# Will this change to a Trainium2 kernel pass its check?

The kernel runs 3 model parts in a row (granite350, mixerl, yuan) on the 8 cores of one Trainium2 chip. It is written with Tile and Bass and kept as a source tree under src/, which a build step joins into one file. The check builds it, runs it in the instruction-level simulator with the race detector on, and compares the outputs with a reference. The source before the change passes.

## The change

~~~diff
--- a/src/order.py
+++ b/src/order.py
@@ -1,36 +1,36 @@
 ORDER = [
-    ("consts",), ("squares", 0), ("scales", 0), ("prepare",), ("turn", 0, 0), ("squares", 1), ("turn", 1, 1), ("project", 0), ("rotate", 0),
-    ("scales", 1), ("squares", 2), ("split", 0), ("squares", 3), ("project", 1), ("rotate", 1), ("turn", 2, 0), ("split", 1), ("others",),
-    ("scales", 2), ("peak", 0, 0), ("row", 0), ("turn", 3, 1), ("peak", 1, 0), ("project", 2), ("rotate", 2), ("row", 1), ("scales", 3),
-    ("score", 0, 0), ("value", 0, 0), ("norm", 0), ("split", 2), ("squares", 4), ("project", 3), ("rotate", 3), ("scales", 4), ("mix", 0),
-    ("peak", 2, 0), ("turn", 4, 0), ("score", 1, 0), ("value", 1, 0), ("send", 0), ("squares", 5), ("norm", 1), ("peak", 2, 1), ("mix", 1),
-    ("split", 3), ("send", 1), ("scales", 5), ("row", 2), ("project", 4), ("rotate", 4), ("score", 2, 0), ("score", 2, 1), ("value", 2, 0),
-    ("value", 2, 1), ("turn", 5, 1), ("norm", 2), ("peak", 3, 0), ("mix", 2), ("split", 4), ("resid", 0), ("peak", 3, 1), ("project", 5),
-    ("rotate", 5), ("row", 3), ("clear", 0), ("send", 2), ("rturn", 0), ("resid", 1), ("turn", 6, 0), ("peak", 4, 0), ("score", 3, 0),
-    ("score", 3, 1), ("value", 3, 0), ("value", 3, 1), ("squares", 6), ("peak", 4, 1), ("split", 5), ("rturn", 1), ("peak", 4, 2), ("resid", 2),
-    ("peak", 4, 3), ("squares", 7), ("scales", 6), ("norm", 3), ("project", 6), ("rotate", 6), ("rturn", 2), ("row", 4), ("mix", 3), ("gscale", 0),
-    ("gate", 0), ("hid", 0), ("peak", 5, 0), ("score", 4, 0), ("score", 4, 1), ("value", 4, 0), ("score", 4, 2), ("value", 4, 1), ("value", 4, 2),
-    ("send", 3), ("hturn", 0), ("scales", 7), ("peak", 5, 1), ("norm", 4), ("turn", 7, 1), ("down", 0), ("dsend", 0), ("peak", 5, 2), ("split", 6),
-    ("mix", 4), ("gscale", 1), ("gate", 1), ("hid", 1), ("peak", 5, 3), ("project", 7), ("rotate", 7), ("hturn", 1), ("row", 5), ("gscale", 2),
-    ("gate", 2), ("hid", 2), ("peak", 6, 0), ("split", 7), ("down", 1), ("dsend", 1), ("peak", 6, 1), ("send", 4), ("hturn", 2), ("peak", 6, 2),
-    ("clear", 1), ("diag", 0), ("fold", 0, 0, 0), ("fold", 0, 1, 0), ("down", 2), ("dsend", 2), ("peak", 6, 3), ("score", 5, 0), ("score", 5, 1),
-    ("value", 5, 0), ("score", 5, 2), ("value", 5, 1), ("value", 5, 2), ("norm", 5), ("clear", 2), ("clear", 3), ("add", 0), ("mstat", 0),
-    ("fold", 1, 0, 0), ("fold", 1, 1, 0), ("row", 6), ("resid", 3), ("peak", 7, 0), ("rturn", 3), ("add", 1), ("mstat", 1), ("peak", 7, 1),
-    ("resid", 4), ("mix", 5), ("peak", 7, 2), ("add", 2), ("mstat", 2), ("peak", 7, 3), ("fold", 2, 0, 0), ("fold", 2, 1, 0), ("rturn", 4),
-    ("row", 7), ("mvec",), ("gscale", 3), ("gate", 3), ("hid", 3), ("send", 5), ("score", 6, 0), ("score", 6, 1), ("value", 6, 0), ("score", 6, 2),
-    ("value", 6, 1), ("score", 6, 3), ("value", 6, 2), ("value", 6, 3), ("mcenter", 0), ("mscale", 0), ("mcenter", 1), ("mscale", 1), ("mcenter", 2),
-    ("mscale", 2), ("norm", 6), ("fold", 3, 0, 0), ("fold", 3, 1, 0), ("hturn", 3), ("mup", 0), ("mup", 1), ("mup", 2), ("down", 3), ("dsend", 3),
-    ("mix", 6), ("mdn",), ("mout",), ("resid", 5), ("gscale", 4), ("gate", 4), ("hid", 4), ("send", 6), ("fold", 4, 0, 0), ("fold", 4, 1, 0),
-    ("rturn", 5), ("score", 7, 0), ("score", 7, 1), ("value", 7, 0), ("score", 7, 2), ("value", 7, 1), ("score", 7, 3), ("value", 7, 2),
-    ("value", 7, 3), ("hturn", 4), ("fold", 5, 0, 0), ("fold", 5, 1, 0), ("norm", 7), ("down", 4), ("dsend", 4), ("add", 3), ("mix", 7), ("mprep", 0), ("mprep", 1), ("mprep", 2), ("mprep", 3),
-    ("gscale", 5), ("gate", 5), ("hid", 5), ("resid", 6), ("fold", 6, 0, 0), ("fold", 6, 1, 0), ("rturn", 6), ("hturn", 5), ("fold", 7, 0, 0),
-    ("fold", 7, 1, 0), ("send", 7), ("add", 4), ("mdev",), ("mcup", 0), ("mcup", 1), ("mrow",), ("mcor", 0), ("mcup", 2), ("mcor", 1), ("mcup", 3),
-    ("mcor", 2), ("mcor", 3), ("mcdn", 0), ("mcdn", 1), ("resid", 7), ("mcdn", 2), ("mbias",), ("madd", 0), ("rturn", 7), ("gscale", 6), ("gate", 6),
-    ("hid", 6), ("madd", 1), ("mhand", 0), ("mhand", 1), ("home", 0), ("down", 5), ("dsend", 5), ("hturn", 6), ("madd", 2), ("down", 6), ("dsend", 6),
-    ("gscale", 7), ("gate", 7), ("hid", 7), ("hturn", 7), ("down", 7), ("dsend", 7), ("home", 1), ("yscale",), ("ygate", 0), ("yrow",), ("yact", 0),
-    ("ygate", 1), ("yact", 1), ("yhid", 0), ("ygate", 2), ("yact", 2), ("yhid", 1), ("ygate", 3), ("yact", 3), ("yhid", 2), ("ygate", 4), ("yact", 4),
-    ("yhid", 3), ("ygate", 5), ("yact", 5), ("yhid", 4), ("yhid", 5), ("ydn", 0, 0), ("add", 5), ("ydn", 0, 1), ("add", 6), ("ydn", 1, 0), ("add", 7),
-    ("home", 2), ("yadd", 0, 0), ("ydn", 1, 1), ("show", 0), ("show", 1), ("show", 2), ("yadd", 0, 1), ("yadd", 1, 0), ("show", 3), ("yadd", 1, 1),
-    ("show", 4),
+    ("consts",), ("turn", 0, 0), ("squares", 0), ("scales", 0), ("clear", 0), ("clear", 1), ("clear", 2), ("prepare",), ("turn", 1, 1), ("clear", 3),
+    ("project", 0), ("squares", 1), ("turn", 2, 0), ("scales", 1), ("squares", 2), ("project", 1), ("rotate", 0), ("squares", 3), ("scales", 2),
+    ("project", 2), ("rotate", 1), ("split", 0), ("scales", 3), ("split", 1), ("rotate", 2), ("peak", 0, 0), ("split", 2), ("row", 0), ("peak", 1, 0),
+    ("turn", 3, 1), ("score", 0, 0), ("row", 1), ("peak", 2, 0), ("peak", 2, 1), ("others",), ("value", 0, 0), ("score", 1, 0), ("norm", 0),
+    ("row", 2), ("mix", 0), ("value", 1, 0), ("score", 2, 0), ("norm", 1), ("send", 0), ("score", 2, 1), ("mix", 1), ("value", 2, 0), ("value", 2, 1),
+    ("project", 3), ("norm", 2), ("send", 1), ("squares", 4), ("mix", 2), ("rotate", 3), ("turn", 4, 0), ("split", 3), ("scales", 4), ("turn", 5, 1),
+    ("send", 2), ("resid", 0), ("project", 4), ("rturn", 0), ("resid", 1), ("mvec",), ("rotate", 4), ("rturn", 1), ("squares", 5), ("turn", 6, 0),
+    ("resid", 2), ("scales", 5), ("peak", 3, 0), ("project", 5), ("rturn", 2), ("rotate", 5), ("gate", 0), ("squares", 6), ("scales", 6),
+    ("gscale", 0), ("split", 4), ("gscale", 1), ("gate", 1), ("hid", 0), ("split", 5), ("gscale", 2), ("hturn", 0), ("gate", 2), ("hid", 1),
+    ("squares", 7), ("down", 0), ("hid", 2), ("scales", 7), ("hturn", 1), ("project", 6), ("dsend", 0), ("down", 1), ("rotate", 6), ("hturn", 2),
+    ("down", 2), ("dsend", 1), ("split", 6), ("turn", 7, 1), ("dsend", 2), ("peak", 3, 1), ("add", 0), ("project", 7), ("row", 3), ("rotate", 7),
+    ("peak", 4, 0), ("add", 1), ("split", 7), ("mstat", 0), ("mstat", 1), ("score", 3, 0), ("peak", 4, 1), ("mprep", 0), ("mprep", 1), ("add", 2),
+    ("mstat", 2), ("fold", 0, 0, 0), ("value", 3, 0), ("score", 3, 1), ("mprep", 2), ("home", 0), ("mcenter", 0), ("value", 3, 1), ("mcenter", 1),
+    ("mscale", 0), ("mprep", 3), ("mscale", 1), ("norm", 3), ("fold", 0, 1, 0), ("mup", 0), ("diag", 1), ("mup", 1), ("mcenter", 2), ("mix", 3),
+    ("peak", 4, 2), ("mscale", 2), ("peak", 4, 3), ("send", 3), ("fold", 1, 0, 1), ("mup", 2), ("row", 4), ("peak", 5, 0), ("peak", 5, 1), ("mdn",),
+    ("score", 4, 0), ("score", 4, 1), ("score", 4, 2), ("value", 4, 0), ("resid", 3), ("value", 4, 1), ("value", 4, 2), ("norm", 4), ("mout",),
+    ("peak", 5, 2), ("peak", 5, 3), ("rturn", 3), ("mix", 4), ("fold", 1, 1, 1), ("send", 4), ("diag", 2), ("row", 5), ("peak", 6, 0), ("peak", 6, 1),
+    ("score", 5, 0), ("score", 5, 1), ("score", 5, 2), ("peak", 6, 2), ("value", 5, 0), ("peak", 6, 3), ("value", 5, 1), ("fold", 2, 0, 1),
+    ("value", 5, 2), ("row", 6), ("gscale", 3), ("norm", 5), ("peak", 7, 0), ("gate", 3), ("fold", 2, 1, 0), ("mdev",), ("mix", 5), ("score", 6, 0),
+    ("mcup", 0), ("hid", 3), ("send", 5), ("fold", 3, 0, 0), ("mcup", 1), ("mrow",), ("mbias",), ("mcup", 2), ("fold", 3, 1, 0), ("diag", 4),
+    ("mcor", 0), ("mcor", 1), ("mcup", 3), ("hturn", 3), ("value", 6, 0), ("mcor", 2), ("peak", 7, 1), ("mcor", 3), ("down", 3), ("mcdn", 0),
+    ("dsend", 3), ("mcdn", 1), ("mcdn", 2), ("resid", 4), ("resid", 5), ("score", 6, 1), ("madd", 0), ("add", 3), ("mhand", 0), ("rturn", 4),
+    ("rturn", 5), ("value", 6, 1), ("score", 6, 2), ("madd", 1), ("score", 6, 3), ("peak", 7, 2), ("mhand", 1), ("value", 6, 2), ("value", 6, 3),
+    ("norm", 6), ("peak", 7, 3), ("fold", 4, 0, 1), ("mix", 6), ("madd", 2), ("send", 6), ("row", 7), ("gscale", 4), ("gscale", 5), ("fold", 4, 1, 1),
+    ("gate", 4), ("hid", 4), ("fold", 5, 0, 0), ("gate", 5), ("fold", 5, 1, 0), ("diag", 6), ("hturn", 4), ("hid", 5), ("score", 7, 0),
+    ("score", 7, 1), ("down", 4), ("dsend", 4), ("resid", 6), ("hturn", 5), ("value", 7, 0), ("value", 7, 1), ("score", 7, 2), ("score", 7, 3),
+    ("down", 5), ("rturn", 6), ("value", 7, 2), ("dsend", 5), ("value", 7, 3), ("norm", 7), ("fold", 6, 0, 1), ("mix", 7), ("send", 7), ("yscale",),
+    ("add", 4), ("fold", 6, 1, 0), ("diag", 7), ("home", 1), ("gscale", 6), ("fold", 7, 0, 1), ("gate", 6), ("fold", 7, 1, 0), ("hid", 6),
+    ("ygate", 0), ("yrow",), ("ygate", 1), ("yact", 0), ("yact", 1), ("yhid", 0), ("ygate", 2), ("yact", 2), ("yhid", 1), ("ygate", 3), ("yact", 3),
+    ("yhid", 2), ("ygate", 4), ("yact", 4), ("yhid", 3), ("ygate", 5), ("yact", 5), ("yhid", 4), ("yhid", 5), ("hturn", 6), ("ydn", 0, 0),
+    ("ydn", 0, 1), ("ydn", 1, 0), ("yadd", 0, 0), ("ydn", 1, 1), ("yadd", 0, 1), ("add", 5), ("down", 6), ("yadd", 1, 0), ("dsend", 6), ("resid", 7),
+    ("rturn", 7), ("yadd", 1, 1), ("add", 6), ("gate", 7), ("gscale", 7), ("hid", 7), ("hturn", 7), ("down", 7), ("dsend", 7), ("add", 7),
+    ("home", 2), ("show", 0), ("show", 1), ("show", 2), ("show", 3), ("show", 4),
 ]
 
~~~

## Review

The change replaces the whole ORDER list in src/order.py. Which files make up src/, and which of them are therefore candidates for the code that consumes ORDER?

~~~text
$ wc -l src/*
    1 src/NAME
  206 src/build.py
   69 src/common/arena.py
    7 src/common/banks.py
   14 src/common/columns.py
   29 src/common/consts.py
   13 src/common/exchange.py
   22 src/common/home.py
    7 src/common/isa.py
   20 src/common/kit.py
   44 src/common/parts.py
   19 src/common/pe.py
   20 src/common/rms.py
   11 src/common/stream.py
   14 src/common/swiglu.py
  105 src/granite350/attend.py
    7 src/granite350/config.py
   63 src/granite350/ffn.py
   12 src/granite350/finish.py
   72 src/granite350/front.py
   48 src/granite350/output.py
   41 src/granite350/plan.py
   27 src/granite350/prepare.py
   16 src/granite350/scales.py
   21 src/main.py
  101 src/mixerl/channels.py
    2 src/mixerl/config.py
   28 src/mixerl/finish.py
   32 src/mixerl/norm.py
   14 src/mixerl/plan.py
   14 src/mixerl/prepare.py
   63 src/mixerl/tokens.py
   35 src/order.py
   32 src/outputs.py
   28 src/schedule.py
    5 src/yuan/config.py
   31 src/yuan/down.py
   45 src/yuan/fold.py
   64 src/yuan/gate.py
   17 src/yuan/plan.py
 1419 total
~~~

The listing gave 1419 lines in total, with src/schedule.py at 28 lines and src/main.py at 21. How does src/schedule.py turn ORDER into calls, and does it impose any check on the order?

~~~text
$ cat -n src/schedule.py | sed -n '1,28p'
1	from src import order, outputs
2	from src.common import consts, stream
3	from src.granite350 import attend, ffn, finish as granite_finish, front, output, plan as granite_plan, prepare, scales
4	from src.mixerl import channels, finish as mixer_finish, norm, plan as mixer_plan, prepare as mixer_prepare, tokens
5	from src.yuan import down, fold, gate, plan as yuan_plan
6	STEPS = {
7	    "consts": consts.emit, "clear": consts.clear, "home": outputs.send, "show": outputs.show,
8	    "prepare": prepare.fold, "others": prepare.others, "squares": scales.squares, "scales": scales.scales,
9	    "turn": front.turn, "project": front.project, "rotate": front.rotate, "split": front.split,
10	    "peak": attend.peak, "row": attend.row, "score": attend.score, "value": attend.value, "norm": attend.norm, "mix": attend.mix,
11	    "send": output.send_mix, "resid": output.residual, "rturn": output.turn,
12	    "gscale": ffn.scales, "gate": ffn.gate, "hid": ffn.hidden, "hturn": ffn.turn, "down": ffn.down, "dsend": ffn.send_parts, "add": granite_finish.add,
13	    "mvec": mixer_prepare.spread, "mstat": norm.stats, "mcenter": norm.center, "mscale": norm.scale, "mup": tokens.up, "mdn": tokens.down,
14	    "mout": tokens.hand_out, "mprep": channels.prepare, "mdev": channels.deviations, "mrow": channels.rows, "mcup": channels.up, "mcor": channels.correct,
15	    "mbias": channels.add_bias, "mcdn": channels.down,
16	    "madd": mixer_finish.add, "mhand": mixer_finish.hand_over,
17	    "diag": fold.diagonals, "fold": fold.fold, "yscale": gate.scales, "yrow": gate.rows, "ygate": gate.gate, "yact": gate.activate, "yhid": gate.hidden,
18	    "ydn": down.down, "yadd": down.add,
19	}
20	def run(k):
21	    for load in granite_plan.loads(k):
22	        stream.issue(k, load)
23	    stream.trickle(k, mixer_plan.loads(k) + yuan_plan.loads(k), 500)
24	    left = {"free": tuple((b, (k.pe, 0)) for b in range(8))}
25	    left["junk"], left["rotation"] = (k.act, 0), (k.dve, 0)
26	    at = (0, 0, 0, 0)
27	    for what, *args in order.ORDER:
28	        at = STEPS[what](k, *args, at, left)
~~~

The listing named src/common/arena.py with 69 lines as a likely place of memory placement. How does src/common/arena.py place tiles, and does the placement depend on the order of the steps?

~~~text
$ cat -n src/common/arena.py | sed -n '1,69p'
1	from types import SimpleNamespace
2	from src.common.isa import BANK, BF, F32, P
3	CONSTS = {
4	    "ident": ((128,), BF), "mask": ((128,), BF), "mask_t": ((2, 128), BF), "ones": ((128,), F32), "neg": ((128,), F32),
5	    "half": ((8,), F32), "onesb": ((128,), BF), "negb": ((128,), BF), "rows": ((128,), BF), "cols": ((45,), F32), "colb": ((16,), BF),
6	}
7	GRANITE_W = {"g_wo": ((8, 128), BF), "g_wgu": ((8, 512), BF), "g_wd": ((2, 1024), BF)}
8	MIXER_W = {"m_wtu": ((3, 512), BF), "m_wtd": ((4, 384), BF), "m_wup": ((8, 512), BF), "m_wdn": ((4, 1024), BF), "m_row": ((3, 128), BF), "m_vec": ((3, 128), BF)}
9	YUAN_W = {"y_w": ((8, 1376), BF), "y_wd": ((6, 2048), BF), "y_stage": ((3, 1376), BF), "y_fold": ((2, 344), F32), "y_dg": ((2, 128), BF)}
10	KEPT = {
11	    "m_bs": ((3, 6), F32), "m_bg": ((3, 8, 6), F32), "g_yall0": ((3, 1024), BF), "g_yall1": ((2, 1024), BF), "g_yall2": ((3, 1024), BF), "m_yall": ((3, 1024), BF),
12	    "g_y": ((8, 128), BF), "m_y": ((3, 128), BF), "g_part": ((3, 1024), BF), "g_parts": ((3, 8, 128), BF),
13	}
14	GRANITE_FRONT = {
15	    "g_x": ((8, 1024), BF), "g_wqkv": ((8, 256), BF), "g_gain": ((8,), BF), "g_ga": ((8,), F32), "g_cs": ((8, 2, 32), BF), "g_rstd": ((8,), F32), "g_xt": ((3, 8, 128), BF), "g_ss": ((8,), F32), "g_csr": ((3, 2, 32), F32), "g_t1": ((3, 2, 32), F32), "g_t2": ((3, 2, 32), F32),
16	    "g_qk": ((3, 192), BF), "g_q": ((8, 2, 128), BF), "g_k": ((1024,), BF), "g_v": ((8, 66), BF), "g_nmx": ((2, 2), F32),
17	    "g_nm": ((2,), BF), "g_p": ((8, 2, 128), BF), "g_rs": ((2,), F32), "g_mixn": ((128,), BF),
18	}
19	GRANITE_FFN = {
20	    "g_xs": ((8, 128), BF), "g_mix": ((8, 128), BF), "g_mixg": ((3, 8, 128), BF), "g_x1n": ((8, 128), F32), "g_x1b": ((2, 128), BF),
21	    "g_junk1": ((8, 128), BF), "g_x1": ((8, 65), F32), "g_x1g": ((3, 8, 65), F32), "g_hr": ((8,), F32), "g_cc": ((8,), F32),
22	    "g_th": ((256,), F32), "g_tmp": ((256,), F32), "g_hid": ((2, 256), BF), "g_hidt": ((2, 128), BF),
23	}
24	JUNK = {"y_w": YUAN_W["y_w"], "g_junk": ((1024,), BF)}
25	MIXER = {
26	    "m_h2g": ((8, 210), F32), "m_h": ((3, 128), F32), "m_hb": ((3, 128), BF), "m_u": ((4, 128), BF), "m_mv": ((3, 2), F32), "m_rs": ((3,), F32), "m_sh": ((3,), F32),
27	    "m_x2": ((3, 128), F32), "m_xb": ((3, 128), BF), "m_h2t": ((210,), F32), "m_hid": ((4, 384), BF), "m_srow": ((512,), BF), "m_bcol": ((4,), F32),
28	    "m_rh": ((2, 3), BF), "m_nm": ((3,), BF), "m_nrow": ((384,), BF), "m_rows": ((384,), F32), "m_junk": ((2, 128), BF), "y_t": ((130,), F32), "y_g": ((8, 130), F32),
29	    "m_parts": ((3, 8, 128), BF),
30	}
31	MIXER_PART = {"m_part": ((3, 1024), BF)}
32	MIXER_PRE = {"m_h2g": MIXER["m_h2g"], "m_pre": ((2, 384), F32)}
33	YUAN = {
34	    "y_hr": ((2,), F32), "y_r": ((2,), F32), "y_rh": ((2, 2), BF), "y_rows": ((256,), F32), "y_gh": ((3, 256), F32), "y_th": ((3, 256), F32),
35	    "y_hid": ((6, 256), BF),
36	}
37	YUAN_PARTS = {"y_part": ((4, 1024), BF), "y_parts": ((4, 8, 128), BF)}
38	YUAN_OUT = {"y_yall0": ((2, 8, 128), BF), "y_yall1": ((2, 8, 128), BF), "y_y": ((2, 2, 128), BF)}
39	LAYOUT = [
40	    ("consts", CONSTS, None), ("granite_w", GRANITE_W, None), ("mixer_w", MIXER_W, None), ("yuan_w", YUAN_W, None), ("kept", KEPT, None),
41	    ("junk", JUNK, "yuan_w"), ("front", GRANITE_FRONT, None), ("ffn", GRANITE_FFN, None), ("mixer", MIXER, "front"), ("mixer_part", MIXER_PART, "front"), ("mixer_pre", MIXER_PRE, "front"), ("yuan", {**MIXER, **YUAN}, "front"), ("yuan_out", YUAN_OUT, "front"),
42	    ("yuan_parts", YUAN_PARTS, "mixer_w"),
43	]
44	SIZE = {BF: 2, F32: 4}
45	def bytes_of(shape, dtype):
46	    n = SIZE[dtype]
47	    for d in shape:
48	        n *= d
49	    return (n + 31) // 32 * 32
50	def offsets():
51	    base, end, out = {}, 0, {}
52	    for region, tensors, on in LAYOUT:
53	        at = base[region] = end if on is None else base[on]
54	        for name, (shape, dtype) in tensors.items():
55	            out[name] = at
56	            at += bytes_of(shape, dtype)
57	        end = max(end, at)
58	    return out, end
59	def slab_of(nc):
60	    return nc.sbuf_tensor("slab", [P, offsets()[1] // 4], F32)
61	def open_slab(nc):
62	    table, size = offsets()
63	    start = nc.sbuf_base - size
64	    assert start % 32 == 0
65	    return SimpleNamespace(
66	        **{name: nc.alloc_sbuf_tensor_at(name, [P, *shape], dtype, offset=start + table[name])
67	           for name, (shape, dtype) in {name: x for _, tensors, _ in LAYOUT for name, x in tensors.items()}.items()})
68	def open_banks(nc):
69	    return [nc.alloc_psum_tensor(f"bank{i}", [P, BANK], F32) for i in range(8)]
~~~

src/schedule.py lines 27 to 28 call each step in ORDER with a chained at and left and check nothing about the order; src/common/arena.py lines 40 to 43 overlay mixer, mixer_part, mixer_pre, yuan and yuan_out on front, yuan_parts on mixer_w, g_junk on yuan_w. The overlays make the front tiles the first hazard: a mixer tile written before the last read of g_x, g_wqkv, g_xt or g_qk. Which front steps read and write those tiles, and on which engines?

~~~text
$ cat -n src/granite350/front.py | sed -n '1,72p'
1	from src.common import banks, pe as group
2	from src.common.isa import A, BF, F, P
3	SLOTS = 3
4	def turn(k, t, on_act, at, left):
5	    nc, m, s = k.nc, k.t, t % SLOTS
6	    pe, act, dve, pool = at
7	    bank = left["front", t] = banks.take(k, left)
8	    b, to = k.banks[bank][:].bitcast(BF), m.g_xt[:, s].rearrange("p c n -> p (c n)")
9	    nc.tensor.wait_ge(*left["ident"])
10	    nc.tensor.wait_ge(k.load[f"x{t}"], 16)
11	    group.turn(nc, b, [m.g_x[:, t, c::8] for c in range(8)], m.ident).then_inc(k.pe, 1)
12	    if not on_act:
13	        nc.vector.wait_ge(k.pe, pe + 1)
14	        nc.vector.tensor_copy(to, b).then_inc(k.dve, 1)
15	        left["x turned", t] = (k.dve, dve + 1)
16	        return pe + 1, act, dve + 1, pool
17	    nc.scalar.wait_ge(k.pe, pe + 1)
18	    nc.scalar.copy(to, b).then_inc(k.act, 1)
19	    left["x turned", t] = (k.act, act + 1)
20	    return pe + 1, act + 1, dve, pool
21	def project(k, t, at, left):
22	    nc, m, s = k.nc, k.t, t % SLOTS
23	    pe, act, dve, pool = at
24	    qkv = k.banks[left["front", t]][:, 0:256]
25	    rstd = m.g_rstd[:, t : t + 1]
26	    nc.tensor.wait_ge(*left["x turned", t])
27	    for folded in left["w_qkv"]:
28	        nc.tensor.wait_ge(*folded)
29	    group.product(nc, qkv, [(m.g_xt[:, s, c], m.g_wqkv[:, c]) for c in range(8)]).then_inc(k.pe, 1)
30	    nc.gpsimd.wait_ge(*left["rstd", t])
31	    if t >= SLOTS:
32	        nc.gpsimd.wait_ge(*left["bank read", t - SLOTS])
33	    nc.gpsimd.wait_ge(k.load["cs0" if t < 3 else "cs1"], 32)
34	    nc.gpsimd.tensor_scalar(out=m.g_csr[:, s], in0=m.g_cs[:, t], scalar1=rstd, scalar2=None, op0=A.mult).then_inc(k.pool, 1)
35	    left["projected", t], left["scaled tables", t] = (k.pe, pe + 1), (k.pool, pool + 1)
36	    return pe + 1, act, dve, pool + 1
37	def rotate(k, t, at, left):
38	    nc, m, s = k.nc, k.t, t % SLOTS
39	    pe, act, dve, pool = at
40	    qkv = k.banks[left["front", t]][:, 0:256]
41	    nc.vector.wait_ge(*left["scaled tables", t])
42	    nc.vector.wait_ge(*left["projected", t])
43	    z = qkv[:, 0:192].rearrange("p (h s n) -> p h s n", h=3, s=2)
44	    cos = m.g_csr[:, s, 0:1].unsqueeze(1).broadcast_to([P, 3, 2, 32])
45	    nc.vector.wait_ge(*left["rotation"])
46	    nc.vector.tensor_tensor(out=m.g_t1[:], in0=z, in1=cos, op=A.mult).then_inc(k.dve, 1)
47	    sin = m.g_csr[:, s, 1:2].broadcast_to([P, 3, 32])
48	    for half in range(2):
49	        nc.vector.scalar_tensor_tensor(out=m.g_t2[:, :, half], in0=z[:, :, 1 - half], scalar=2.0 * half - 1.0, in1=sin, op0=A.mult, op1=A.mult).then_inc(k.dve, 1)
50	    nc.vector.wait_ge(k.dve, dve + 3)
51	    nc.vector.tensor_tensor(out=m.g_qk[:, s].rearrange("p (h s n) -> p h s n", h=3, s=2), in0=m.g_t1[:], in1=m.g_t2[:], op=A.add).then_inc(k.dve, 1)
52	    left["bank read", t] = (k.dve, dve + 3)
53	    left["rotated", t] = left["rotation"] = (k.dve, dve + 4)
54	    return pe, act, dve + 4, pool
55	def split(k, t, at, left):
56	    nc, m, s = k.nc, k.t, t % SLOTS
57	    pe, act, dve, pool = at
58	    b = k.banks[left["front", t]]
59	    bank = b[:].bitcast(BF)
60	    nc.scalar.wait_ge(*left["rstd", t])
61	    nc.scalar.wait_ge(*left["bank read", t])
62	    nc.scalar.activation(out=m.g_v[:, t, 0:64], in_=b[:, 192:256], func=F.Copy, scale=m.g_rstd[:, t : t + 1]).then_inc(k.act, 1)
63	    nc.tensor.wait_ge(*left["rotated", t])
64	    nc.tensor.wait_ge(k.act, act + 1)
65	    group.turn(nc, bank, [m.g_qk[:, s, h * 64 : h * 64 + 64] for h in range(3)], m.ident).then_inc(k.pe, 1)
66	    nc.scalar.wait_ge(k.pe, pe + 1)
67	    nc.scalar.copy(m.g_q[0:64, t].rearrange("p h n -> p (h n)"), bank[0:64, 0:256]).then_inc(k.act, 1)
68	    nc.scalar.copy(m.g_k[0:64, t * P : t * P + P], bank[0:64, 256:384]).then_inc(k.act, 1)
69	    left["v", t] = (k.act, act + 1)
70	    left["qk", t] = (k.act, act + 3)
71	    banks.give(left, left["front", t], left["qk", t])
72	    return pe + 1, act + 3, dve, pool
~~~

src/granite350/front.py lines 31 to 32 have project wait on the bank read three turns back and lines 11 to 16 leave g_xt to the tensor order; line 7 takes a bank through banks.take, from src/common/banks.py. What does it do when no bank is free, and which engine waits?

~~~text
$ cat -n src/common/banks.py | sed -n '1,7p'
1	def take(k, left):
2	    (bank, ready), *rest = left["free"]
3	    left["free"] = tuple(rest)
4	    k.nc.tensor.wait_ge(*ready)
5	    return bank
6	def give(left, bank, ready):
7	    left["free"] += ((bank, ready),)
~~~

src/granite350/ffn.py holds gscale, gate, hid, hturn, down and dsend, which the change interleaves differently, for example gscale 1 before gate 1 and hid 0. Which tiles and semaphores do these steps share across turns?

~~~text
$ cat -n src/granite350/ffn.py | sed -n '1,63p'
1	from src.common import banks, exchange, parts, pe as group, rms, swiglu
2	from src.common.isa import BF, P
3	from src.granite350.config import EPS, HIDDEN, SLOTS, TILES
4	def scales(k, t, at, left):
5	    m, s = k.t, t % SLOTS
6	    landed = (k.x1_in[s], exchange.PIECE * (t // SLOTS + 1))
7	    at = rms.gate_scales(k, at, m.g_x1g[:, s, :, 64:65].rearrange("p r o -> p (r o)"), m.g_hr[:, t : t + 1], m.g_cc[:, t : t + 1], EPS, landed)
8	    left["scales read", t] = (k.dve, at[2])
9	    left["gate scales", t] = at[3]
10	    return at
11	def gate(k, t, at, left):
12	    nc, m, s = k.nc, k.t, t % SLOTS
13	    pe, act, dve, pool = at
14	    x = [m.g_x1g[:, s, r, 0:64].bitcast(BF) for r in range(8)]
15	    nc.tensor.wait_ge(k.load["w_gu"], 32)
16	    nc.tensor.wait_ge(k.x1_in[s], exchange.PIECE * (t // SLOTS + 1))
17	    pair = left["gate banks", t] = [None, None]
18	    for half, c in enumerate((0, HIDDEN)):
19	        bank = pair[half] = banks.take(k, left)
20	        group.product(nc, k.banks[bank][:, 0:HIDDEN], [(x[r], m.g_wgu[:, r, c : c + HIDDEN]) for r in range(8)]).then_inc(k.pe, 1)
21	    left["gates", t] = pe
22	    left["x1 read", t] = (k.pe, pe + 2)
23	    return pe + 2, act, dve, pool
24	def hidden(k, t, at, left):
25	    m, pe, pool = k.t, left["gates", t], left["gate scales", t]
26	    if t > 0:
27	        k.nc.scalar.wait_ge(*left["hidden", t - 1])
28	    g, u = (k.banks[b][:, 0:HIDDEN] for b in left["gate banks", t])
29	    at = swiglu.activate(k, at, g, u, m.g_hr[:, t : t + 1], m.g_cc[:, t : t + 1], m.g_th[:], m.g_tmp[:], m.g_hid[:, t % 2], (pool - 1, pool, pe + 1, pe + 2))
30	    left["hidden", t] = (k.dve, at[2])
31	    for bank, ready in zip(left["gate banks", t], (at[2] - 1, at[2])):
32	        banks.give(left, bank, (k.dve, ready))
33	    return at
34	def turn(k, t, at, left):
35	    nc, m = k.nc, k.t
36	    pe, act, dve, pool = at
37	    bank = banks.take(k, left)
38	    b = k.banks[bank][:].bitcast(BF)[:, 0:HIDDEN]
39	    nc.tensor.wait_ge(*left["hidden", t])
40	    group.turn(nc, b, [m.g_hid[:, t % 2, j * P : j * P + P] for j in range(2)], m.ident).then_inc(k.pe, 1)
41	    nc.scalar.wait_ge(k.pe, pe + 1)
42	    nc.scalar.copy(m.g_hidt[:].rearrange("p j n -> p (j n)"), b).then_inc(k.act, 1)
43	    left["turned", t] = (k.act, act + 1)
44	    banks.give(left, bank, left["turned", t])
45	    return pe + 1, act + 1, dve, pool
46	def down(k, t, at, left):
47	    nc, m = k.nc, k.t
48	    pe, act, dve, pool = at
49	    nc.tensor.wait_ge(k.load["w_d"], 16)
50	    nc.tensor.wait_ge(*left["turned", t])
51	    pair = left["down banks", t] = [None, None]
52	    for half in range(2):
53	        b = pair[half] = banks.take(k, left)
54	        group.product(nc, k.banks[b][:], [(m.g_hidt[:, j], m.g_wd[:, j, half * 512 : half * 512 + 512]) for j in range(2)]).then_inc(k.pe, 1)
55	    left["down", t] = pe + 2
56	    return pe + 2, act, dve, pool
57	def send_parts(k, t, at, left):
58	    at = parts.spread(k, "g", t, at, left["down banks", t], left, left["down", t])
59	    if t + SLOTS < TILES:
60	        k.nc.gpsimd.wait_ge(*left["x1 read", t])
61	        k.nc.gpsimd.wait_ge(*left["scales read", t])
62	        exchange.credit(k, k.x1_ok[t % SLOTS])
63	    return at
~~~

src/granite350/output.py holds send, resid and rturn; src/common/arena.py gives three slots each to g_mixg in line 20 and to g_x1g in line 21. What orders a send against the earlier read of its slot?

~~~text
$ cat -n src/granite350/output.py | sed -n '1,48p'
1	from src.common import banks, columns, exchange, pe as group
2	from src.common.isa import A, BF, F, P
3	from src.granite350.config import RESIDUAL, SLOTS, TILES
4	def send_mix(k, t, at, left):
5	    nc, m, s = k.nc, k.t, t % SLOTS
6	    nc.gpsimd.wait_ge(*left["mix", t])
7	    if t >= SLOTS:
8	        nc.gpsimd.wait_ge(k.mix_ok[s], exchange.CREDIT * (t // SLOTS))
9	    exchange.gather(k, m.g_mixg[:, s], m.g_mix[:, t], k.mix_in[s])
10	    return at
11	def residual(k, t, at, left):
12	    nc, m, s = k.nc, k.t, t % SLOTS
13	    pe, act, dve, pool = at
14	    bank = banks.take(k, left)
15	    b = k.banks[bank][:, 0:P]
16	    nc.tensor.wait_ge(k.load["w_o"], 16)
17	    nc.tensor.wait_ge(k.mix_in[s], exchange.PIECE * (t // SLOTS + 1))
18	    group.product(nc, b, [(m.g_mixg[:, s, r], m.g_wo[:, r]) for r in range(8)]).then_inc(k.pe, 1)
19	    nc.vector.wait_ge(k.load["xs"], 16)
20	    nc.vector.wait_ge(k.pe, pe + 1)
21	    nc.vector.scalar_tensor_tensor(out=m.g_x1n[:, t], in0=b, scalar=RESIDUAL, in1=m.g_xs[:, t], op0=A.mult, op1=A.add).then_inc(k.dve, 1)
22	    nc.vector.wait_ge(k.dve, dve + 1)
23	    nc.vector.tensor_copy(m.g_x1b[:, t % 2], m.g_x1n[:, t]).then_inc(k.dve, 1)
24	    nc.scalar.wait_ge(k.dve, dve + 1)
25	    stat = m.g_x1[:, t, 64:65]
26	    nc.scalar.activation(out=m.g_junk1[:, t], in_=m.g_x1n[:, t], func=F.Square, scale=2.0**-4, accum_out=stat).then_inc(k.act, 1)
27	    banks.give(left, bank, (k.dve, dve + 1))
28	    left["x1", t], left["mix read", t] = (k.dve, dve + 2), (k.pe, pe + 1)
29	    return pe + 1, act + 1, dve + 2, pool
30	def turn(k, t, at, left):
31	    nc, m, s = k.nc, k.t, t % SLOTS
32	    pe, act, dve, pool = at
33	    bank = banks.take(k, left)
34	    b = k.banks[bank][:].bitcast(BF)[:, 0:P]
35	    nc.tensor.wait_ge(*left["x1", t])
36	    group.turn(nc, b, [m.g_x1b[:, t % 2]], m.ident).then_inc(k.pe, 1)
37	    nc.scalar.wait_ge(*left["columns"])
38	    nc.scalar.wait_ge(k.pe, pe + 1)
39	    nc.scalar.activation(out=m.g_x1[:, t, 0:64].bitcast(BF), in_=b, func=F.Copy, scale=columns.col(k, "g_m")).then_inc(k.act, 1)
40	    banks.give(left, bank, (k.act, act + 1))
41	    nc.gpsimd.wait_ge(k.act, act + 1)
42	    if t >= SLOTS:
43	        nc.gpsimd.wait_ge(k.x1_ok[s], exchange.CREDIT * (t // SLOTS))
44	    exchange.gather(k, m.g_x1g[:, s], m.g_x1[:, t], k.x1_in[s])
45	    if t + SLOTS < TILES:
46	        nc.gpsimd.wait_ge(*left["mix read", t])
47	        exchange.credit(k, k.mix_ok[s])
48	    return pe + 1, act + 1, dve, pool
~~~

src/common/banks.py takes the oldest free bank and waits on the tensor engine. The change alters the arguments of diag and fold. What does src/yuan/fold.py do with those arguments and with y_stage, y_fold and y_dg?

~~~text
$ cat -n src/yuan/fold.py | sed -n '1,45p'
1	from src.common import banks, columns, pe as group
2	from src.common.isa import A, F
3	from src.yuan.config import HIDDEN, STAGES
4	HALF = HIDDEN // 2
5	def diagonals(k, c, at, left):
6	    nc, m = k.nc, k.t
7	    pe, act, dve, pool = at
8	    nc.gpsimd.wait_ge(*left["columns"])
9	    if "diagonals read" in left:
10	        nc.gpsimd.wait_ge(*left["diagonals read"])
11	    for q in range(2):
12	        nc.gpsimd.tensor_scalar(out=m.y_dg[:, q], in0=m.ident[:], scalar1=columns.col(k, "y_g", 8 * q + c), scalar2=None, op0=A.mult).then_inc(k.pool, 1)
13	    left["diagonals", c] = (k.pool, pool + 2)
14	    return pe, act, dve, pool + 2
15	def fold(k, c, h, on_pe, at, left):
16	    nc, m = k.nc, k.t
17	    pe, act, dve, pool = at
18	    for engine in (nc.tensor,) if on_pe else (nc.scalar, nc.vector):
19	        engine.wait_ge(*left["diagonals", c] if on_pe else left["columns"])
20	        engine.wait_ge(k.load[f"w{c}"], 128)
21	    for i in range(2):
22	        n, a = 4 * c + 2 * h + i, h * HIDDEN + i * HALF
23	        w, second, part = m.y_w[:, c, a : a + HALF], m.y_stage[:, c % STAGES, a : a + HALF], m.y_fold[:, i]
24	        if on_pe:
25	            bank = banks.take(k, left)
26	            b = k.banks[bank][:, 0:HALF]
27	            group.product(nc, b, [(m.y_dg[:, 0], w), (m.y_dg[:, 1], second)]).then_inc(k.pe, 1)
28	            pe += 1
29	            engine, copy = (nc.scalar, nc.scalar.copy) if i == 0 else (nc.vector, nc.vector.tensor_copy)
30	            engine.wait_ge(k.pe, pe)
31	            if n > 0:
32	                engine.wait_ge(k.fold, n)
33	            copy(w, b).then_inc(k.fold, 1)
34	            banks.give(left, bank, (k.fold, n + 1))
35	            left["diagonals read"] = (k.pe, pe)
36	        else:
37	            if n > 1:
38	                nc.scalar.wait_ge(k.fold, n - 1)
39	            nc.scalar.activation(out=part, in_=w, func=F.Copy, scale=columns.col(k, "y_g", c)).then_inc(k.act, 1)
40	            act += 1
41	            nc.vector.wait_ge(k.act, act)
42	            if n > 0:
43	                nc.vector.wait_ge(k.fold, n)
44	            nc.vector.scalar_tensor_tensor(out=w, in0=second, scalar=columns.col(k, "y_g", 8 + c), in1=part, op0=A.mult, op1=A.add).then_inc(k.fold, 1)
45	    return pe, act, dve, pool
~~~

The fold lines chain every increment of k.fold through lines 31 to 43, and y_dg waits on its readers in line 10. In src/common/arena.py line 32 m_pre lies on the bytes of m_h, m_hb and m_u after m_h2g. Does mprep write m_pre, and who orders that against mcenter, which now follows mprep 0?

~~~text
$ cat -n src/mixerl/channels.py | sed -n '1,80p'
1	from src.common import banks, columns, exchange, parts, pe as group, rms
2	from src.common.isa import A, BF, F, P
3	from src.mixerl.config import EPS, TILES
4	def prepare(k, j, at, left):
5	    nc, m = k.nc, k.t
6	    pe, act, dve, pool = at
7	    cols = slice(j * P, j * P + P)
8	    nc.tensor.wait_ge(k.load["w_up"], 128)
9	    nc.tensor.wait_ge(*left["columns"])
10	    pair = [banks.take(k, left) for _ in range(2)]
11	    row, col = k.banks[pair[0]][0:1, 0:P], k.banks[pair[1]][:, 0:1]
12	    group.product(nc, row, [(m.colb[:, r : r + 1], m.m_wup[:, r, cols]) for r in range(8)]).then_inc(k.pe, 1)
13	    group.product(nc, col, [(m.m_wup[:, r, cols], m.colb[:, 8 + r : 9 + r]) for r in range(8)]).then_inc(k.pe, 1)
14	    nc.scalar.wait_ge(k.pe, pe + 1)
15	    nc.scalar.copy(m.m_srow[0:1, cols], row).then_inc(k.act, 1)
16	    nc.vector.wait_ge(k.pe, pe + 2)
17	    nc.vector.tensor_tensor(out=m.m_bcol[:, j : j + 1], in0=col, in1=columns.col(k, "b_up", j), op=A.add).then_inc(k.dve, 1)
18	    left["s row", j], left["bias column", j] = (k.act, act + 1), (k.dve, dve + 1)
19	    banks.give(left, pair[0], left["s row", j])
20	    banks.give(left, pair[1], left["bias column", j])
21	    return pe + 2, act + 1, dve + 1, pool
22	def up(k, j, at, left):
23	    nc, m = k.nc, k.t
24	    bank = left["m_hid in", j] = banks.take(k, left)
25	    b = k.banks[bank][:, 0 : TILES * P]
26	    nc.tensor.wait_ge(k.h2_in, exchange.PIECE)
27	    for r in range(8):
28	        nc.tensor.matmul(b, lhsT=m.m_wup[:, r, j * P : j * P + P], rhs=m.m_h2g[:, r, 0:192].bitcast(BF), start=r == 0, stop=False)
29	    return at
30	def deviations(k, at, left):
31	    nc, m = k.nc, k.t
32	    pe, act, dve, pool = at
33	    nc.vector.wait_ge(k.h2_in, exchange.PIECE)
34	    for i in range(TILES):
35	        nc.vector.bn_aggr(out=m.m_mv[:, i], in_=m.m_h2g[:, :, 192 + 6 * i : 198 + 6 * i]).then_inc(k.dve, 1)
36	    nc.gpsimd.wait_ge(k.dve, dve + 3)
37	    rms.inverse_root(k, at, m.m_mv[:, :, 1], m.m_rs[:], EPS)
38	    nc.vector.wait_ge(k.dve, dve + 3)
39	    nc.vector.tensor_tensor(out=m.m_nm[:], in0=m.m_sh[:], in1=m.m_mv[:, :, 0], op=A.subtract).then_inc(k.dve, 1)
40	    nc.vector.wait_ge(k.pool, pool + 2)
41	    nc.vector.tensor_copy(m.m_rh[:, 0], m.m_rs[:]).then_inc(k.dve, 1)
42	    nc.vector.wait_ge(k.dve, dve + 5)
43	    nc.vector.tensor_tensor(out=m.m_rh[:, 1], in0=m.m_rs[:], in1=m.m_rh[:, 0], op=A.subtract).then_inc(k.dve, 1)
44	    left["m deviations"] = (k.dve, dve + 6)
45	    return pe, act, dve + 6, pool + 2
46	def rows(k, at, left):
47	    nc, m = k.nc, k.t
48	    pe, act, dve, pool = at
49	    pair = [banks.take(k, left) for _ in range(2)]
50	    b = [k.banks[x] for x in pair]
51	    nc.tensor.wait_ge(*left["m deviations"])
52	    for i in range(TILES):
53	        nc.tensor.matmul(b[0][0:1, i * P : i * P + P], lhsT=m.m_nm[:, i : i + 1], rhs=m.ident[:], start=i == 0, stop=i == TILES - 1)
54	    mm = group.spread(nc, b[1], [[m.m_rh[:, q, i : i + 1] for q in range(2)] for i in range(TILES)], m.ident)
55	    mm.then_inc(k.pe, 1)
56	    nc.scalar.wait_ge(k.pe, pe + 1)
57	    nc.scalar.copy(m.m_nrow[0:1, :], b[0][0:1, 0 : TILES * P]).then_inc(k.act, 1)
58	    nc.scalar.copy(m.m_rows[:], b[1][:, 0 : TILES * P]).then_inc(k.act, 1)
59	    left["n row"], left["r rows"] = (k.act, act + 1), (k.act, act + 2)
60	    banks.give(left, pair[0], left["n row"])
61	    banks.give(left, pair[1], left["r rows"])
62	    return pe + 1, act + 2, dve, pool
63	def correct(k, j, at, left):
64	    nc, m = k.nc, k.t
65	    pe, act, dve, pool = at
66	    bank = left["m_hid in", j]
67	    b, pre = k.banks[bank][:, 0 : TILES * P], m.m_pre[:, j % 2]
68	    nc.tensor.wait_ge(*left["s row", j])
69	    nc.tensor.wait_ge(*left["n row"])
70	    nc.tensor.matmul(b, lhsT=m.m_srow[0:1, j * P : j * P + P], rhs=m.m_nrow[0:1, :], start=False, stop=True).then_inc(k.pe, 1)
71	    nc.vector.wait_ge(*left["r rows"])
72	    if j > 1:
73	        nc.vector.wait_ge(*left["hid", j - 2])
74	    nc.vector.wait_ge(k.pe, pe + 1)
75	    nc.vector.tensor_tensor(out=pre, in0=b, in1=m.m_rows[:], op=A.mult).then_inc(k.dve, 1)
76	    nc.scalar.wait_ge(*left["bias column", j])
77	    nc.scalar.wait_ge(k.dve, dve + 1)
78	    nc.scalar.activation(out=m.m_hid[:, j], in_=pre, func=F.Gelu_apprx_tanh, bias=m.m_bcol[:, j : j + 1]).then_inc(k.act, 1)
79	    left["hid", j] = (k.act, act + 1)
80	    banks.give(left, bank, (k.dve, dve + 1))
~~~

mprep writes m_srow and m_bcol (src/mixerl/channels.py lines 15 and 17), while m_pre, which shares bytes with m_h, is written in line 75, in mcor. Which tiles do stats, center and scale in src/mixerl/norm.py write, on which engines and after which waits?

~~~text
$ cat -n src/mixerl/norm.py | sed -n '1,32p'
1	from src.common import columns, exchange, rms
2	from src.common.isa import A
3	from src.mixerl.config import EPS
4	def stats(k, i, at, left):
5	    nc, m = k.nc, k.t
6	    pe, act, dve, pool = at
7	    nc.vector.wait_ge(*left["y0", i])
8	    nc.vector.bn_stats(out=m.m_bs[:, i], in_=m.g_y[:, i]).then_inc(k.dve, 1)
9	    nc.gpsimd.wait_ge(k.dve, dve + 1)
10	    exchange.gather(k, m.m_bg[:, i], m.m_bs[:, i], k.stat_in[i])
11	    return pe, act, dve + 1, pool
12	def center(k, i, at, left):
13	    nc, m = k.nc, k.t
14	    pe, act, dve, pool = at
15	    mean, var = m.m_mv[:, i, 0:1], m.m_mv[:, i, 1:2]
16	    nc.vector.wait_ge(k.stat_in[i], exchange.PIECE)
17	    nc.vector.bn_aggr(out=m.m_mv[:, i], in_=m.m_bg[:, i]).then_inc(k.dve, 1)
18	    nc.gpsimd.wait_ge(k.dve, dve + 1)
19	    rms.inverse_root(k, at, var, m.m_rs[:, i : i + 1], EPS)
20	    nc.vector.wait_ge(k.dve, dve + 1)
21	    nc.vector.wait_ge(*left["m_vec"])
22	    nc.vector.scalar_tensor_tensor(out=m.m_h[:, i], in0=m.g_y[:, i], scalar=mean, in1=m.m_vec[:, 0], op0=A.subtract, op1=A.mult).then_inc(k.dve, 1)
23	    nc.vector.tensor_tensor(out=m.m_sh[:, i : i + 1], in0=mean, in1=columns.col(k, "b_td", i), op=A.add).then_inc(k.dve, 1)
24	    left["centered", i], left["shift", i], left["deviation", i] = (k.dve, dve + 2), (k.dve, dve + 3), (k.pool, pool + 2)
25	    return pe, act, dve + 3, pool + 2
26	def scale(k, i, at, left):
27	    nc, m = k.nc, k.t
28	    nc.vector.wait_ge(*left["deviation", i])
29	    nc.vector.wait_ge(*left["centered", i])
30	    nc.vector.scalar_tensor_tensor(out=m.m_hb[:, i], in0=m.m_h[:, i], scalar=m.m_rs[:, i : i + 1], in1=m.m_vec[:, 1], op0=A.mult, op1=A.add).then_inc(k.dve, 1)
31	    left["h", i] = (k.dve, at[2] + 1)
32	    return at[0], at[1], at[2] + 1, at[3]
~~~

Lines 67 to 76 of src/mixerl/channels.py write m_pre on the vector engine only in mcor after a tensor wait, so mprep does not touch it. The g_junk bytes lie on those after y_w. Which loads in src/yuan/plan.py touch y_wd and y_stage, and what do they wait on?

~~~text
$ cat -n src/yuan/plan.py | sed -n '1,17p'
1	from src.common.isa import P
2	from src.yuan.config import BLOCKS, HIDDEN, STAGES
3	ALL = ("core_a", "core_b", "hbm")
4	SPEC = {"yuan_w_gate": (None, ALL), "yuan_w_up": (None, ALL), "yuan_w_down": (ALL, None)}
5	SETS = {**{f"w{c}": 8 for c in range(8)}, "wd": 24}
6	def loads(k):
7	    m = k.t
8	    out = []
9	    for c in range(8):
10	        for half, to, row in ((0, m.y_w[:, c], c * P), (1, m.y_stage[:, c % STAGES], 1024 + c * P)):
11	            for i, n in enumerate(("yuan_w_gate", "yuan_w_up")):
12	                ready = (k.fold, 4 * (c - STAGES) + 2 * i + 2) if half and c >= STAGES else None
13	                for a in (0, HIDDEN // 2):
14	                    out.append((f"w{c}", ready, to[:, i * HIDDEN + a : i * HIDDEN + a + HIDDEN // 2], k.ins[n][row : row + P, a : a + HIDDEN // 2]))
15	    for j, (a, n) in enumerate(BLOCKS):
16	        out += [("wd", None, m.y_wd[0:n, j, b : b + 512], k.ins["yuan_w_down"][a : a + n, b : b + 512]) for b in range(0, 2048, 512)]
17	    return out
~~~

src/yuan/plan.py lines 12 to 16 gate y_stage on k.fold and queue y_wd last. Which engine reads m_xb in mout in src/mixerl/tokens.py, and what orders the gather of m_h2t?

~~~text
$ cat -n src/mixerl/tokens.py | sed -n '34,63p'
34	    nc.vector.wait_ge(k.pe, pe + 1)
35	    for i in range(TILES):
36	        nc.vector.scalar_tensor_tensor(out=m.m_x2[:, i], in0=b[:, i * P : i * P + P], scalar=columns.col(k, "b_td", i), in1=m.g_y[:, i], op0=A.add, op1=A.add).then_inc(k.dve, 1)
37	        nc.vector.wait_ge(*left["shift", i])
38	        nc.vector.wait_ge(k.dve, dve + 2 * i + 1)
39	        nc.vector.tensor_scalar(out=m.m_xb[:, i], in0=m.m_x2[:, i], scalar1=m.m_sh[:, i : i + 1], scalar2=None, op0=A.subtract).then_inc(k.dve, 1)
40	        left["xb", i] = (k.dve, dve + 2 * i + 2)
41	    for i in range(TILES):
42	        nc.vector.bn_stats(out=m.m_h2t[:, 192 + 6 * i : 198 + 6 * i], in_=m.m_x2[:, i]).then_inc(k.dve, 1)
43	    banks.give(left, bank, (k.dve, dve + 5))
44	    left["x2"] = (k.dve, dve + 9)
45	    return pe + 1, act, dve + 9, pool
46	def hand_out(k, at, left):
47	    nc, m = k.nc, k.t
48	    pe, act, dve, pool = at
49	    to = m.m_h2t[:, 0:192].bitcast(BF)
50	    nc.scalar.wait_ge(*left["columns"])
51	    for q, tiles in enumerate(((0, 1), (2,))):
52	        n, a = len(tiles) * P, tiles[0] * P
53	        bank = banks.take(k, left)
54	        b = k.banks[bank][:].bitcast(BF)[:, 0:n]
55	        nc.tensor.wait_ge(*left["xb", tiles[-1]])
56	        group.turn(nc, b, [m.m_xb[:, i] for i in tiles], m.ident).then_inc(k.pe, 1)
57	        nc.scalar.wait_ge(k.pe, pe + q + 1)
58	        nc.scalar.activation(out=to[:, a : a + n], in_=b, func=F.Copy, scale=columns.col(k, "g_own")).then_inc(k.act, 1)
59	        banks.give(left, bank, (k.act, act + q + 1))
60	    nc.gpsimd.wait_ge(k.act, act + 2)
61	    nc.gpsimd.wait_ge(*left["x2"])
62	    exchange.gather(k, m.m_h2g[:], m.m_h2t[:], k.h2_in)
63	    return pe + 2, act + 2, dve, pool
~~~

In src/mixerl/tokens.py mout reads m_xb, and bn_stats reads m_x2 on the vector engine. The body of src/mixerl/prepare.py stays unread and is open.

## Verdict

1. The change reorders the steps and moves folds to the tensor engine. Counts are chained (src/schedule.py 28).
2. Mixer on front bytes: mprep 0 follows project 7, and its writers wait on the tensor engine (channels.py 14-17). mcenter follows rotate 7 on the vector engine, which waited on project 7 and its tables (front.py 41-42). m_pre is written in mcor only after a tensor wait (line 74), behind mup and mdn.
3. Remote m_h2g: mout follows stat_in from each core (norm.py 16), sent after rotate 7.
4. Folds: each copy on the tensor path waits for k.fold n (fold.py 31-33). diag 2, 4, 6 and 7 wait for the last tensor read (line 10). y_stage reloads count the same chain (yuan/plan.py 12). y_wd over g_junk queues behind fold 20, likely safe after squares 7.
5. Rings: send 3 to 7 follow rturn 0 to 4, rturn 3 to 7 follow dsend 0 to 4, so credits precede their waits.
6. Single buffers: down t precedes hturn t+1.
7. Banks: gate 1 runs with two front banks and gate 0's pair held, six with its own, below eight.
8. Heaviest risk: step 2, which holds. Open: the body of mvec, src/mixerl/prepare.py, and the swiglu and rms scratch, likely harmless.

Forecast: passes.

## The check

~~~text
tile_stack_granite350_mixerl_yuan.py: 38 modules, 1252 lines
Relative error of output 0 in the simulator: 1.579e-03
Relative error of output 1 in the simulator: 3.446e-03
Relative error of output 2 in the simulator: 4.530e-03
1 passed
~~~

## What the pass rests on

The check answered that the changed order holds, with output errors from 1.579e-03 to 4.530e-03. The wait on the key diagonals read in src/yuan/fold.py line 10 guards y_dg, which five diag steps now write. Which lines of src touch y_dg or that key?

~~~text
$ grep -rnE 'y_dg|diagonals|block|schedule\.run|open_slab' src
src/main.py:16:            schedule.run(k)
src/schedule.py:17:    "diag": fold.diagonals, "fold": fold.fold, "yscale": gate.scales, "yrow": gate.rows, "ygate": gate.gate, "yact": gate.activate, "yhid": gate.hidden,
src/common/kit.py:5:    k = SimpleNamespace(tc=tc, nc=nc, ins=ins, t=arena.open_slab(nc), banks=arena.open_banks(nc), sends=0, credits=0)
src/common/arena.py:9:YUAN_W = {"y_w": ((8, 1376), BF), "y_wd": ((6, 2048), BF), "y_stage": ((3, 1376), BF), "y_fold": ((2, 344), F32), "y_dg": ((2, 128), BF)}
src/common/arena.py:61:def open_slab(nc):
src/common/home.py:12:        for ready, slots, block, landed in sends:
src/common/home.py:14:            g.remote_dma(slots[:, rank], block, landed, k.posted, home.peer_pid, home.peer_routing_id, home.peer_dma_mask)
src/common/pe.py:5:def turn(nc, out, blocks, ident):
src/common/pe.py:7:    for b in blocks:
src/yuan/fold.py:5:def diagonals(k, c, at, left):
src/yuan/fold.py:9:    if "diagonals read" in left:
src/yuan/fold.py:10:        nc.gpsimd.wait_ge(*left["diagonals read"])
src/yuan/fold.py:12:        nc.gpsimd.tensor_scalar(out=m.y_dg[:, q], in0=m.ident[:], scalar1=columns.col(k, "y_g", 8 * q + c), scalar2=None, op0=A.mult).then_inc(k.pool, 1)
src/yuan/fold.py:13:    left["diagonals", c] = (k.pool, pool + 2)
src/yuan/fold.py:19:        engine.wait_ge(*left["diagonals", c] if on_pe else left["columns"])
src/yuan/fold.py:27:            group.product(nc, b, [(m.y_dg[:, 0], w), (m.y_dg[:, 1], second)]).then_inc(k.pe, 1)
src/yuan/fold.py:35:            left["diagonals read"] = (k.pe, pe)
~~~

The grep over src shows that y_dg is written in src/yuan/fold.py line 12 and read in line 27, with the wait in line 10 between a rewrite and the earlier reads. Does the kernel fail once lines 9 and 10 are taken away, and with which message?

Line 10 of src/yuan/fold.py makes gpsimd wait for the last tensor read of y_dg before the next diag step rewrites it. The changed order puts send 4 between fold 1,1,1 and diag 2; that send waits for mix 4, which precedes fold 1,1,1 on the tensor engine. Without line 10 nothing orders the gpsimd write of y_dg for diag 2 after the matmuls of fold 1,1,1, so the race detector should report a RaceCondition between gpsimd and the tensor engine, likely on y_dg.

~~~diff
--- a/src/yuan/fold.py
+++ b/src/yuan/fold.py
@@ -6,8 +6,6 @@
     nc, m = k.nc, k.t
     pe, act, dve, pool = at
     nc.gpsimd.wait_ge(*left["columns"])
-    if "diagonals read" in left:
-        nc.gpsimd.wait_ge(*left["diagonals read"])
     for q in range(2):
         nc.gpsimd.tensor_scalar(out=m.y_dg[:, q], in0=m.ident[:], scalar1=columns.col(k, "y_g", 8 * q + c), scalar2=None, op0=A.mult).then_inc(k.pool, 1)
     left["diagonals", c] = (k.pool, pool + 2)
~~~

The build should succeed and the simulator should stop with a data race: likely a RaceCondition on y_dg, between the gpsimd tensor_scalar in line 12 of the original file and the tensor matmuls of fold 1,1,1.

~~~text
tile_stack_granite350_mixerl_yuan.py: 38 modules, 1250 lines
E   concourse.bass_interp.WorkerRaceCondition: Worker process crashed during simulation: 3 (exit code 1), 8 (exit code 1)
E   Worker 3 raised bass_rust.RaceCondition: Single-core race (core 2)
E   WRITE(timed_kernel/y_dg_118) without proper synchronization with prior op READ(timed_kernel/y_dg_118) which is PE instruction #469, but this WRITE is only synchronized with PE instructions through #468.
E   Prior Instruction I-2738 :  PE Matmult wait:S[act]>=84 out=[dt.float32@bank7_set:[[512, 128], [1, 344]]] in=[dt.bfloat16@timed_kernel/y_w_114_set+2064:[[11008, 128], [1, 344]], dt.bfloat16@timed_kernel/y_dg_118_set:[[256, 128], [1, 128]]] start_tensor_calc=True stop_tensor_calc=False tile_size=(128, 128) tile_position=(0, 0)  layer=timed_kernel
E   Current Instruction I-2753 :  PL TensorScalarPtr wait:S[dve]>=39 out=[dt.bfloat16@timed_kernel/y_dg_118_set:[[256, 128], [1, 128]]] in=[dt.bfloat16@timed_kernel/ident_94_set:[[128, 128], [1, 128]], dt.float32@timed_kernel/cols_103_set+14:[[45, 128], [1, 1]]] op0=AluOpType.mult reverse0=False op1=AluOpType.bypass reverse1=False apply_transpose=False is_tensor_scalar_addr=False is_scalar_tensor_tensor=False is_tensor_tensor_scan=False negate_second_output=False  update:S[pool]++1 layer=timed_kernel
E   Prior READ AP: PhysicalAccessPattern(ap=[[256, 128], [1, 128]], offset=0, dtype=dt.bfloat16, dynamic_ap_info=None, memref='timed_kernel/y_dg_118', memsetref='timed_kernel/y_dg_118_set', shape_register=None, bass_ap=None)
E   Current WRITE AP: PhysicalAccessPattern(ap=[[256, 128], [1, 128]], offset=0, dtype=dt.bfloat16, dynamic_ap_info=None, memref='timed_kernel/y_dg_118', memsetref='timed_kernel/y_dg_118_set', shape_register=None, bass_ap=None)
E   Shadow view of prior READ:824
E   Shadow view of current WRITE:824
E   Prior Instruction Traceback:
E     File "test_sim_stack_granite350_mixerl_yuan.py", line 1161, in test_tile_stack_granite350_mixerl_yuan
E       _rtest()
E     File "test_sim_stack_granite350_mixerl_yuan.py", line 867, in test_tile_stack_granite350_mixerl_yuan
E       _ret = tile_stack_granite350_mixerl_yuan_kernel(tc, ins, outs)
E     File "src/main.py:16, in tile_stack_granite350_mixerl_yuan_kernel
E       schedule__run(k)
E     File "src/schedule.py:28, in schedule__run
E       at = schedule__STEPS[what](k, *args, at, left)
E     File "src/yuan/fold.py:25, in yuan_fold__fold
E       common_pe__product(nc, b, [(m.y_dg[:, 0], w), (m.y_dg[:, 1], second)]).then_inc(k.pe, 1)
E     File "src/common/pe.py:3, in common_pe__product
E       last = nc.tensor.matmul(out, lhsT=lhs, rhs=rhs, start=i == 0, stop=i == len(pairs) - 1)
E   Current Instruction Traceback:
E     File "test_sim_stack_granite350_mixerl_yuan.py", line 1161, in test_tile_stack_granite350_mixerl_yuan
E       _rtest()
E     File "test_sim_stack_granite350_mixerl_yuan.py", line 867, in test_tile_stack_granite350_mixerl_yuan
E       _ret = tile_stack_granite350_mixerl_yuan_kernel(tc, ins, outs)
E     File "src/main.py:16, in tile_stack_granite350_mixerl_yuan_kernel
E       schedule__run(k)
E     File "src/schedule.py:28, in schedule__run
E       at = schedule__STEPS[what](k, *args, at, left)
E     File "src/yuan/fold.py:10, in yuan_fold__diagonals
E       nc.gpsimd.tensor_scalar(out=m.y_dg[:, q], in0=m.ident[:], scalar1=common_columns__col(k, "y_g", 8 * q + c), scalar2=None, op0=common_isa__A.mult).then_inc(k.pool, 1)
E   caused by RuntimeError: in instruction I-2753: OpDebugInfo(OpDebugInfoData { op_name: None, tensorizer_id: None, filename: Some("tile_stack_granite350_mixerl_yuan.py"), lineno: Some(992), bass_funcname: Some("yuan_fold__diagonals"), kernel_name: Some("test_tile_stack_granite350_mixerl_yuan:timed_kernel"), 
E   (The other workers' errors are in this exception's `raised`, and on stderr.)
1 failed
~~~

## Why

The changed ORDER writes y_dg in diag 1, 2, 4, 6 and 7 and has seven folds read it on the tensor engine. In src/yuan/fold.py, line 35 records the latest tensor read under "diagonals read", and line 10 makes gpsimd wait for it before line 12 writes y_dg again. With lines 9 and 10 removed, the race detector reported a RaceCondition: a gpsimd write of y_dg was synchronized with PE instructions only through #468, while the prior read was #469. The passing run and this one isolate that wait; they do not isolate the credits, bank counts or overlays.

In these runs, repeated writes of y_dg held with the wait on its last tensor read and raced without it, while the source before the change, with one diag step and no tensor fold, had no such read to wait for.

Read before the verdict: src/schedule.py:1-28, src/common/arena.py:1-69, src/granite350/front.py:1-72, src/common/banks.py:1-7, src/granite350/ffn.py:1-63, src/granite350/output.py:1-48, src/yuan/fold.py:1-45, src/mixerl/channels.py:1-80, src/mixerl/norm.py:1-32, src/yuan/plan.py:1-17, src/mixerl/tokens.py:34-63.
